# Will this change to a Trainium2 kernel pass its check?

The kernel runs 3 model parts in a row (gte, moonl, ernie) on the 8 cores of one Trainium2 chip. It is written with Tile and Bass and kept as a source tree under src/, which a build step joins into one file. The check builds it, runs it in the instruction-level simulator with the race detector on, and compares the outputs with a reference. The source before the change passes.

## The change

~~~diff
--- a/src/ernie/mlp.py
+++ b/src/ernie/mlp.py
@@ -14,6 +14,8 @@
             for t in range(8):
                 last = pe.matmul(out[:, f], w[:, t, f * 128 : f * 128 + 128], e.h2A[:, t, :], start=t == 0, stop=t == 7)
         last.then_inc(s.ep, 1)
+def pe_down(k):
+    pe, e, s = k.nc.tensor, k.e, k.s
     pe.wait_ge(s.eh, 2)
     y = k.bank.f32(7, 192).rearrange("p (t n) -> p t n", t=8)
     for m in range(8):
@@ -24,6 +26,8 @@
     act, e, s = k.nc.scalar, k.e, k.s
     act.wait_ge(s.ep, GATE)
     act.activation(e.eact[:], k.bank.f32(4, 72), ACT.Silu).then_inc(s.eh, 1)
+def act_part(k):
+    act, e, s = k.nc.scalar, k.e, k.s
     act.wait_ge(s.ep, DOWN)
     act.copy(e.epart[:], k.bank.f32(7, 192)).then_inc(s.ed, 1)
 def dve(k):
--- a/src/gte/side.py
+++ b/src/gte/side.py
@@ -77,11 +77,12 @@
 def dve_out(k):
     norms.ln_dve_out(k, 2, 3, k.g.cS[:], k.g.xgS[:], k.g.rsS[:], col(k, "gte_b_m"), ((k.g.y0S[:], slice(0, SIDE)),))
 def turned(k):
-    return k.bank.bf(3, 768, rows=(0, SIDE))
+    return k.bank.bf(6, 768, rows=(0, SIDE))
 def pe_rows(k):
     pe, s = k.nc.tensor, k.s
     pe.wait_ge(s.kev_a, len(keys.ON_ACT))
     pe.wait_ge(s.kev_d, len(keys.ON_DVE))
+    pe.wait_ge(s.fs, 2)
     pe.wait_ge(s.no, norms.Y0S)
     for t in range(6):
         last = pe.transpose(turned(k)[:, t * 128 : t * 128 + 128], k.g.y0S[:, t, :], k.c.id[:])
--- a/src/moonl/first.py
+++ b/src/moonl/first.py
@@ -70,7 +70,7 @@
         k.fill(1)
     last.then_inc(s.fd, 1)
     keys.pe(k, keys.REST)
-    k.fill(20)
+    k.fill(26)
     side.pe_rows(k)
 def act(k):
     act, m, s = k.nc.scalar, k.m, k.s
--- a/src/schedule.py
+++ b/src/schedule.py
@@ -83,8 +83,8 @@
     m_first.pool(k)
     e_oproj.pool(k)
     m_mlp.pool(k, (0, 1, 2))
+    m_rows.pool(k)
     e_mlp.pool(k)
-    m_rows.pool(k)
     m_rows.pool_done(k)
     for sem, sends in ((s.s_mpart, 3), (s.s_f2, 4), (s.sent, 17)):
         nc.gpsimd.wait_ge(sem, sends * SENT)
@@ -120,6 +120,7 @@
     e_oproj.pe(k)
     e_mlp.pe(k)
     m_rows.pe(k)
+    e_mlp.pe_down(k)
     e_mlp.finish_pe(k)
 def act(k):
     consts.act_loads(k)
@@ -146,6 +147,7 @@
     m_mlp.act_parts(k, (0, 1, 2))
     e_mlp.act(k)
     m_rows.act(k)
+    e_mlp.act_part(k)
     e_mlp.finish_act(k)
 def dve(k):
     k.pid_dve = k.nc.vector.partition_id()
@@ -175,11 +177,11 @@
     e_oproj.dve_rows(k)
     m_mlp.dve_own(k)
     e_oproj.dve_all(k)
-    e_mlp.dve(k)
     m_mlp.dve_sum(k)
     m_mlp.dve_last(k)
+    e_mlp.dve(k)
+    m_rows.dve(k)
     e_mlp.dve_part(k)
-    m_rows.dve(k)
     m_rows.dve_land(k)
     e_mlp.finish_dve(k)
 def run(tc, ins, outs):
~~~

## Review

The change splits the ernie mlp into pe_down and act_part, moves turned(k) from bank 3 to bank 6, and reorders the schedule. What order do pool and pe follow in src/schedule.py?

~~~text
$ cat -n src/schedule.py | sed -n '60,139p'
60	    consts.pool(k)
61	    g_qkv.pool_fill(k)
62	    g_turn.pool(k)
63	    g_qkv.pool(k, k.g.wkh, k.g.wk, "wk")
64	    g_qkv.pool(k, k.g.wqh, k.g.wq, "wq")
65	    exchange.hello(k)
66	    consts.pool_loads(k)
67	    attention.pool(k, k.ga)
68	    g_attn.pool(k)
69	    g_oproj.pool(k)
70	    m_reorder.pool(k)
71	    m_first.pool_clear(k)
72	    g_mlp.pool(k)
73	    m_inp.pool(k)
74	    m_proj.pool(k)
75	    m_lift.pool(k)
76	    g_rows.pool(k)
77	    g_side.pool_parts(k)
78	    attention.pool(k, k.ma)
79	    e_mlp.clear(k)
80	    g_side.pool_sum(k)
81	    m_attn.pool(k)
82	    m_oproj.pool(k)
83	    m_first.pool(k)
84	    e_oproj.pool(k)
85	    m_mlp.pool(k, (0, 1, 2))
86	    e_mlp.pool(k)
87	    m_rows.pool(k)
88	    m_rows.pool_done(k)
89	    for sem, sends in ((s.s_mpart, 3), (s.s_f2, 4), (s.sent, 17)):
90	        nc.gpsimd.wait_ge(sem, sends * SENT)
91	def pe(k):
92	    k.pid_pe = k.nc.tensor.partition_id()
93	    k.nc.tensor.wait_ge(k.s.ones, 1)
94	    warm.keep(k, 6, 7)
95	    g_turn.pe(k, (0, 1, 2))
96	    g_turn.pe_biases(k)
97	    g_turn.pe_tables(k)
98	    g_qkv.pe(k, 0)
99	    g_turn.pe(k, (3, 4))
100	    g_qkv.pe(k, 1)
101	    g_qkv.pe(k, 2)
102	    g_qkv.pe_values(k)
103	    g_attn.pe(k, k.ga)
104	    g_turn.pe_own(k)
105	    params.pe(k)
106	    g_oproj.pe(k)
107	    g_mlp.pe(k)
108	    m_inp.pe(k)
109	    m_proj.pe(k)
110	    g_rows.pe(k)
111	    g_side.pe_down(k)
112	    e_keys.pe(k, e_keys.EARLY)
113	    m_lift.pe(k)
114	    m_attn.pe(k, k.ma)
115	    m_oproj.pe(k)
116	    k.fill.give(m_mlp.steps(k))
117	    m_first.pe(k)
118	    e_qkv.pe(k)
119	    e_attn.pe(k)
120	    e_oproj.pe(k)
121	    e_mlp.pe(k)
122	    m_rows.pe(k)
123	    e_mlp.finish_pe(k)
124	def act(k):
125	    consts.act_loads(k)
126	    k.nc.scalar.preload_act_table_set("natural_log_exp_and_others")
127	    g_turn.act(k)
128	    g_qkv.act(k)
129	    attention.act(k, k.ga)
130	    g_turn.act_own(k)
131	    g_oproj.act(k)
132	    g_mlp.act(k)
133	    m_inp.act(k)
134	    m_proj.act(k)
135	    g_side.act_parts(k)
136	    e_keys.act(k, e_keys.EARLY)
137	    m_lift.act(k)
138	    attention.act(k, k.ma)
139	    m_oproj.act(k)
~~~

The lines showed pe ordering m_first, e_qkv, e_attn, e_oproj, e_mlp, m_rows, then finish_pe, and pool ordering e_mlp before m_rows. What do act and dve run after line 139?

~~~text
$ cat -n src/schedule.py | sed -n '139,215p'
139	    m_oproj.act(k)
140	    m_first.act(k)
141	    e_qkv.act(k)
142	    m_mlp.act_up(k, (0,))
143	    e_attn.act(k)
144	    m_mlp.act_up(k, (1, 2))
145	    e_oproj.act(k)
146	    m_mlp.act_parts(k, (0, 1, 2))
147	    e_mlp.act(k)
148	    m_rows.act(k)
149	    e_mlp.finish_act(k)
150	def dve(k):
151	    k.pid_dve = k.nc.vector.partition_id()
152	    g_turn.dve(k)
153	    g_qkv.dve(k)
154	    attention.dve(k, k.ga)
155	    params.dve(k)
156	    g_oproj.dve(k)
157	    g_mlp.dve(k)
158	    m_inp.dve(k)
159	    g_side.dve_hidden(k)
160	    m_proj.dve(k)
161	    g_rows.dve(k)
162	    e_keys.dve(k, e_keys.EARLY)
163	    m_lift.dve(k)
164	    attention.dve(k, k.ma)
165	    m_oproj.dve(k)
166	    m_first.dve(k)
167	    e_qkv.dve(k)
168	    g_side.dve_rows(k)
169	    m_mlp.dve_up(k, (0,))
170	    e_qkv.dve_turn(k)
171	    e_attn.dve(k)
172	    e_attn.dve_mix(k)
173	    m_mlp.dve_up(k, (1, 2))
174	    e_oproj.dve(k)
175	    e_oproj.dve_rows(k)
176	    m_mlp.dve_own(k)
177	    e_oproj.dve_all(k)
178	    e_mlp.dve(k)
179	    m_mlp.dve_sum(k)
180	    m_mlp.dve_last(k)
181	    e_mlp.dve_part(k)
182	    m_rows.dve(k)
183	    m_rows.dve_land(k)
184	    e_mlp.finish_dve(k)
185	def run(tc, ins, outs):
186	    nc = tc.nc
187	    k = SimpleNamespace(tc=tc, nc=nc, ins=ins, outs=outs, s=sems.make(tc), bank=arena.Banks(nc), tables=consts.tables(nc), fill=fill.Fill())
188	    k.c, k.g, k.m, k.e = (arena.place(nc, p) for p in (consts.PLAN, g_plan.PLAN, m_plan.PLAN, e_plan.PLAN))
189	    s = k.s
190	    k.ga, k.ma = g_attn.describe(k), m_attn.describe(k)
191	    placed = [t[:] for part in (k.c, k.g, k.m, k.e) for t in vars(part).values()] + [k.bank.all[:]]
192	    rows = {s.done0: k.g.land0[:], s.done1: k.m.land1[:]}
193	    done = {(sem, 1): [t] for sem, t in rows.items()} | {(s.done2, 2): [t for t in placed if all(t.tensor.name != r.tensor.name for r in rows.values())]}
194	    with tc.tile_critical(name="layers", done=done):
195	        for program in (sp, pool, pe, act, dve):
196	            program(k)
197	    out = outs[0][:, :].rearrange("(j r) d -> j r d", r=8)
198	    out1 = outs[1][:, :].rearrange("(i r) d -> i r d", r=8)
199	    with tc.If(k.pid == 0):
200	        for r in (0, 4):
201	            nc.sync.dma_start(out[16:80, r : r + 4], k.g.land0[0:64, r : r + 4])
202	        nc.sync.dma_start(out[0:16], k.g.land0[64:80])
203	        nc.sync.dma_start(out1[:, 0:4], k.m.land1[0:64])
204	    nc.scalar.dma_start(outs[2][:, :], k.e.erows[:])
205	    nc.scalar.dma_start(out1[:, 4:8], k.m.land1[64:128])
~~~

The pe list showed m_first.pe at line 117, directly after k.fill.give with m_mlp.steps. What does src/moonl/first.py do with k.fill before and after side.pe_rows, and which banks does it hold?

~~~text
$ cat -n src/moonl/first.py | sed -n '1,80p'
1	from src.common import exchange
2	from src.common.consts import col
3	from src.common.exchange import GOT
4	from src.common.isa import ALU, BF, F32, cast, spread
5	from src.common.norms import TABLES, rms_act, rms_pe
6	from src.common.stream import landed
7	from src.ernie import keys
8	from src.gte import side
9	from src.moonl.config import CFG, FIRST, HIDDEN
10	from src.moonl.inp import x
11	SLOT = (1, 0, 2, 3)
12	OWN = SLOT.index(0)
13	N = 8 * FIRST
14	COLS = len(SLOT) * FIRST
15	def normed(k):
16	    return k.m.hF[:, :, 0 : N // 2].bitcast(BF).rearrange("p b (t n) -> p b t n", t=8)
17	def residual(k):
18	    return k.m.hF[:, :, N // 2 : N // 2 + N]
19	def down(k):
20	    return k.bank.f32(6, 8 * COLS).rearrange("p (m b n) -> p b m n", m=8, b=len(SLOT))
21	def columns(ap):
22	    return ap.rearrange("p (t n) -> p t n", t=8)
23	def own(k):
24	    return columns(residual(k)[:, OWN])
25	def dve_residual(k, out):
26	    dve = k.nc.vector
27	    for a, b in ((0, 6), (6, 8)):
28	        dve.tensor_tensor(own(k)[:, a:b], out[:, a:b, 0:FIRST], x(k, a, b - 1)[:, :, 0:FIRST], op=ALU.add).then_inc(k.s.fx, 1)
29	def act_norm(k):
30	    act, m, s = k.nc.scalar, k.m, k.s
31	    act.wait_ge(s.fx, 2)
32	    rms_act(k, 2, 1, own(k), columns(m.fsq[:]), m.frs[:], k.bank.f32(6, FIRST), 8, k.c.eps[:, 1:2])
33	def pe_squares(k):
34	    rms_pe(k, 2, 1, columns(k.m.fsq[:]), k.bank.f32(6, FIRST), range(8))
35	def dve_norm(k):
36	    dve, m, s = k.nc.vector, k.m, k.s
37	    dve.wait_ge(s.fx, 2)
38	    dve.tensor_tensor(columns(m.fxg[:]), own(k), cast(col(k, "moonl_g_m"), FIRST), op=ALU.mult).then_inc(s.ng, 1)
39	    dve.wait_ge(s.ng, 4)
40	    dve.wait_ge(s.nr, 4)
41	    dve.tensor_tensor(normed(k)[:, OWN], columns(m.fxg[:]), spread(m.frs[:], 1, 8), op=ALU.mult).then_inc(s.fh, 1)
42	def pool_send(k):
43	    m, s = k.m, k.s
44	    k.nc.gpsimd.wait_ge(s.fh, 1)
45	    exchange.to_die(k, [(x, m.hF[:, SLOT.index(x)], m.hF[:, OWN], s.xf1) for x in range(1, 4)], s.sent)
46	def pool_clear(k):
47	    k.nc.gpsimd.wait_ge(k.s.op, 1)
48	    k.nc.gpsimd.memset(k.m.mwd[:, 5], 0.0).then_inc(k.s.mz, 1)
49	    k.nc.gpsimd.memset(k.m.land1[:].bitcast(F32), 0.0).then_inc(k.s.mz, 1)
50	def pe(k):
51	    pe, m, s = k.nc.tensor, k.m, k.s
52	    for name in ("mwg", "mwu", "mwd"):
53	        landed(k, pe, name)
54	    pe.wait_ge(s.fh, 1)
55	    pe.wait_ge(s.xf1, 3 * GOT)
56	    for w, b in ((m.mwg, 4), (m.mwu, 5)):
57	        if b == 5:
58	            keys.copied(k, pe, keys.LAST[-1])
59	        out = k.bank.f32(b, len(HIDDEN) * COLS).rearrange("p (f b n) -> p f b n", f=len(HIDDEN), b=len(SLOT))
60	        for f, first in enumerate(HIDDEN):
61	            for t in range(8):
62	                last = pe.matmul(out[:, f], w[:, t, first : first + 128], normed(k)[:, :, t, :], start=t == 0, stop=t == 7)
63	        last.then_inc(s.fg, 1)
64	    side.pe_squares(k)
65	    pe.wait_ge(s.fa, 2)
66	    out = k.bank.f32(6, 8 * COLS).rearrange("p (m c) -> p m c", m=8)
67	    for f in range(len(HIDDEN)):
68	        for i in range(8):
69	            last = pe.matmul(out[:, i], m.mwd[:, f, i * 128 : i * 128 + 128], m.fhid[:, f, :], start=f == 0 and i == 0, stop=f == len(HIDDEN) - 1 and i == 7)
70	        k.fill(1)
71	    last.then_inc(s.fd, 1)
72	    keys.pe(k, keys.REST)
73	    k.fill(20)
74	    side.pe_rows(k)
75	def act(k):
76	    act, m, s = k.nc.scalar, k.m, k.s
77	    keys.act(k, keys.LAST)
78	    act.preload_act_table(CFG.FUNC)
79	    side.act_squares(k)
80	    act.wait_ge(s.fg, 1)
~~~

The matmul at line 69 of first.py writes bank 6 through the view of line 66, and line 71 signals fd, so the moved turned(k) in bank 6 would overlay that sum. Who reads bank 6 afterwards, and which engine increments s.fs?

~~~text
$ cat -n src/moonl/first.py | sed -n '75,130p'
75	def act(k):
76	    act, m, s = k.nc.scalar, k.m, k.s
77	    keys.act(k, keys.LAST)
78	    act.preload_act_table(CFG.FUNC)
79	    side.act_squares(k)
80	    act.wait_ge(s.fg, 1)
81	    act.activation(m.fact[:], k.bank.f32(4, len(HIDDEN) * COLS), CFG.FUNC).then_inc(s.fa, 1)
82	    act.preload_act_table_set(TABLES)
83	    side.act_rstd(k)
84	    keys.act(k, keys.REST)
85	def dve(k):
86	    dve, m, s = k.nc.vector, k.m, k.s
87	    dve.wait_ge(s.fg, 2)
88	    dve.wait_ge(s.fa, 1)
89	    dve.tensor_tensor(m.fhid[:].rearrange("p f c -> p (f c)"), m.fact[:], k.bank.f32(5, len(HIDDEN) * COLS), op=ALU.mult).then_inc(s.fa, 1)
90	    dve.wait_ge(s.fd, 1)
91	    dve.tensor_copy(m.fpart[:].rearrange("p b (m n) -> p b m n", m=8), down(k)).then_inc(s.fp, 1)
92	    for j, x in enumerate((0, 1)):
93	        b = SLOT.index(x)
94	        dve.tensor_tensor(columns(m.fu[:, j]), columns(residual(k)[:, b]), down(k)[:, b], op=ALU.add).then_inc(s.fs, 1)
95	    flat = lambda ap: ap.rearrange("p j n -> p (j n)")
96	    side.dve_out(k)
97	    for x in range(1, 4):
98	        dve.wait_ge(s.fs, x + 1)
99	        dve.wait_ge((s.xp3_1, s.xp3_2, s.xp3_3)[x - 1], 2 * GOT if x == 3 else GOT)
100	        out = k.e.x6[:].rearrange("p j t n -> p (j t n)") if x == 3 else flat(m.fu[:])
101	        dve.tensor_tensor(out, flat(m.fu[:]), flat(m.frecv[:, x - 1]), op=ALU.add).then_inc(s.y3 if x == 3 else s.fs, 1)
102	def pool(k):
103	    m, s = k.m, k.s
104	    k.nc.gpsimd.wait_ge(s.fp, 1)
105	    two, three = SLOT.index(2), SLOT.index(3)
106	    exchange.to_die(k, [(1, m.frecv[:, 0], m.fpart[:, 0:2], s.xp3_1), (2, m.frecv[:, 1], m.fpart[:, two : three + 1], s.xp3_2),
107	                        (3, m.frecv[:, 2, 0], m.fpart[:, three], s.xp3_3), (3, m.frecv[:, 2, 1], m.fpart[:, two], s.xp3_3)], s.s_f2)
108	    side.pool_rows(k)
~~~

Before the change, src/gte/side.py placed turned(k) in bank 3, rows 0 to SIDE. What do pe_rows and its reader do, and which waits protect the copy?

~~~text
$ cat -n src/gte/side.py | sed -n '78,125p'
78	    norms.ln_dve_out(k, 2, 3, k.g.cS[:], k.g.xgS[:], k.g.rsS[:], col(k, "gte_b_m"), ((k.g.y0S[:], slice(0, SIDE)),))
79	def turned(k):
80	    return k.bank.bf(3, 768, rows=(0, SIDE))
81	def pe_rows(k):
82	    pe, s = k.nc.tensor, k.s
83	    pe.wait_ge(s.kev_a, len(keys.ON_ACT))
84	    pe.wait_ge(s.kev_d, len(keys.ON_DVE))
85	    pe.wait_ge(s.no, norms.Y0S)
86	    for t in range(6):
87	        last = pe.transpose(turned(k)[:, t * 128 : t * 128 + 128], k.g.y0S[:, t, :], k.c.id[:])
88	    last.then_inc(s.rwp, 1)
89	def dve_rows(k):
90	    dve, g, s = k.nc.vector, k.g, k.s
91	    dve.wait_ge(s.rwp, 2)
92	    dve.tensor_copy(g.rows[64:80], turned(k)).then_inc(s.rw, 1)
93	    dve.wait_ge(s.rw, 2)
94	    dve.tensor_copy(g.land0[:, 0, :], g.rows[:]).then_inc(s.rw, 1)
95	def pool_rows(k):
96	    k.nc.gpsimd.wait_ge(k.s.rw, 2)
97	    exchange.to_first(k, [k.g.land0[64:80, r, :] for r in range(8)], k.g.rows[64:80], k.s.l0)
~~~

The schedule showed m_mlp as the module whose steps fill the pe queue. Which waits and increments do those steps and its act, dve and pool parts have?

~~~text
$ cat -n src/moonl/mlp.py | sed -n '1,80p'
1	from src.common import exchange, mlp, norms
2	from src.common.exchange import GOT
3	from src.common.isa import ALU
4	from src.moonl.config import CFG
5	G0, D0, P0, U0 = 4, 5, 4, 6
6	def steps(k):
7	    pe, m, s = k.nc.tensor, k.m, k.s
8	    pe.wait_ge(s.no, norms.H2)
9	    pe.wait_ge(s.xx2, 3 * GOT)
10	    for g in range(len(CFG.GROUPS)):
11	        yield from mlp.up_steps(k, CFG, m.h2[:], m.mwg, m.mwu, g, G0)
12	    yield from mlp.down_steps(k, CFG, m.mhid, m.mwd, G0)
13	def act_up(k, groups, back=True):
14	    k.nc.scalar.preload_act_table(CFG.FUNC)
15	    for g in groups:
16	        mlp.up_act(k, CFG, k.m.mact, g, G0)
17	    if back:
18	        k.nc.scalar.preload_act_table_set(norms.TABLES)
19	def act_parts(k, runs):
20	    for j in runs:
21	        mlp.part_act(k, CFG, k.m.mpart, j, D0)
22	def dve_up(k, groups):
23	    for g in groups:
24	        mlp.up_dve(k, CFG, k.m.mact, k.m.mhid, g, G0)
25	def dve_own(k):
26	    mlp.own_dve(k, CFG, k.m.x2[:].rearrange("p t n -> p (t n)"), k.m.mu[:], D0)
27	def dve_sum(k):
28	    m, s = k.m, k.s
29	    mlp.sum_dve(k, CFG, m.mu[:], m.mrecv, m.mu[:], (s.xp2_1, s.xp2_2, s.xp2_3), U0 + 1)
30	def dve_last(k):
31	    dve, m, s = k.nc.vector, k.m, k.s
32	    x = CFG.ORDER[2]
33	    dve.wait_ge(s.su, U0 + 3)
34	    dve.wait_ge((s.xp2_1, s.xp2_2, s.xp2_3)[x - 1], GOT)
35	    dve.tensor_tensor(m.y1T[:].rearrange("p t n -> p (t n)"), m.mu[:], m.mrecv[:, x - 1], op=ALU.add).then_inc(s.y1, 1)
36	def pool(k, runs):
37	    m, s = k.m, k.s
38	    for j in runs:
39	        x = CFG.ORDER[j]
40	        k.nc.gpsimd.wait_ge(s.pt, P0 + j + 1)
41	        exchange.to_die(k, [(x, m.mrecv[:, x - 1], m.mpart[:, x - 1], (s.xp2_1, s.xp2_2, s.xp2_3)[x - 1])], s.s_mpart)
~~~

The lines of side.py showed a dve copy of turned(k) after rwp 2. The change passes 26 instead of 20 to k.fill, which line 187 of schedule.py makes from fill.Fill(). What does Fill do with the 26 steps that pass ahead of pe_rows?

~~~text
$ cat -n src/common/fill.py | sed -n '1,40p'
1	def run(steps):
2	    for _ in steps:
3	        pass
4	def some(steps, n):
5	    for _ in range(n):
6	        next(steps)
7	class Fill:
8	    def __init__(self):
9	        self.give(iter(()))
10	    def give(self, steps):
11	        self.steps, self.taken = steps, 0
12	    def __call__(self, n):
13	        for _ in range(n):
14	            self.taken += next(self.steps, self) is not self
15	    def beat(self, i, every):
16	        self(i % every == every - 1)
17	    def to(self, n):
18	        self(n - self.taken)
19	    def rest(self):
20	        run(self.steps)
~~~

The calls in moonl/mlp.py showed that up_steps and down_steps lie in src/common/mlp.py. Which banks do those steps write, and which waits stand in them that 26 steps could reach?

~~~text
$ cat -n src/common/mlp.py | sed -n '1,80p'
1	from src.common.isa import ALU
2	SLOTS = 4
3	def bank(k, cfg, b, j):
4	    n = SLOTS * cfg.TOK
5	    return k.bank.f32(b, n, at=j * n)
6	def whole(k, cfg, b, g):
7	    return k.bank.f32(b, len(cfg.GROUPS[g]) * SLOTS * cfg.TOK)
8	def out(k, cfg, slot):
9	    return k.bank.f32(cfg.DOWN + slot, cfg.KT * cfg.TOK)
10	def up_steps(k, cfg, xp, wg, wu, g, g0):
11	    pe, s = k.nc.tensor, k.s
12	    if g >= 2:
13	        pe.wait_ge(s.hd, g0 + g - 1)
14	    for w, b, sem in ((wg, g % 2, s.gt), (wu, 2 + g % 2, s.up)):
15	        for j, f in enumerate(cfg.GROUPS[g]):
16	            first = cfg.TILES[f]
17	            dst = bank(k, cfg, b, j).rearrange("p (s n) -> p s n", s=SLOTS)
18	            for t in range(cfg.KT):
19	                last = pe.matmul(dst, w[:, t, first : first + 128], xp[:, :, t, :], start=t == 0, stop=t == cfg.KT - 1)
20	                if t == cfg.KT - 1 and f == cfg.GROUPS[g][-1]:
21	                    last.then_inc(sem, 1)
22	                yield
23	def up_act(k, cfg, buf, g, g0):
24	    act, s = k.nc.scalar, k.s
25	    src = whole(k, cfg, g % 2, g)
26	    act.wait_ge(s.gt, g0 + g + 1)
27	    if g >= 2:
28	        act.wait_ge(s.hd, g0 + g - 1)
29	    act.activation(buf[:, g % 2, : src.shape[1]], src, cfg.FUNC).then_inc(s.ga, 1)
30	def up_dve(k, cfg, buf, hid, g, g0):
31	    dve, s = k.nc.vector, k.s
32	    src, tiles = whole(k, cfg, 2 + g % 2, g), cfg.GROUPS[g]
33	    dve.wait_ge(s.up, g0 + g + 1)
34	    dve.wait_ge(s.ga, g0 + g + 1)
35	    dst = hid[:, tiles[0] : tiles[-1] + 1, :].rearrange("p m n -> p (m n)")
36	    dve.tensor_tensor(dst, buf[:, g % 2, : src.shape[1]], src, op=ALU.mult).then_inc(s.hd, 1)
37	def down_steps(k, cfg, hid, wd, g0):
38	    pe, s = k.nc.tensor, k.s
39	    for slot in cfg.ORDER:
40	        ps = out(k, cfg, slot)
41	        for g, tiles in enumerate(cfg.GROUPS):
42	            if slot == cfg.ORDER[0]:
43	                pe.wait_ge(s.hd, g0 + (max(g + 1, len(cfg.GROUPS) - 1) if cfg.DOWN < 4 else g + 1))
44	            for f in tiles:
45	                for m in range(cfg.KT):
46	                    last = pe.matmul(ps[:, m * cfg.TOK : (m + 1) * cfg.TOK], wd[:, f, m * 128 : (m + 1) * 128], hid[:, f, slot * cfg.TOK : (slot + 1) * cfg.TOK],
47	                                     start=f == 0 and m == 0, stop=f == len(cfg.TILES) - 1 and m == cfg.KT - 1)
48	                    if f == len(cfg.TILES) - 1 and m == cfg.KT - 1:
49	                        last.then_inc(s.dn, 1)
50	                    yield
51	def part_act(k, cfg, part, j, d0):
52	    act, s = k.nc.scalar, k.s
53	    x = cfg.ORDER[j]
54	    act.wait_ge(s.dn, d0 + j + 1)
55	    act.copy(part[:, x - 1], out(k, cfg, x)).then_inc(s.pt, 1)
56	def own_dve(k, cfg, x, u, d0):
57	    k.nc.vector.wait_ge(k.s.dn, d0 + SLOTS)
58	    k.nc.vector.tensor_tensor(u, x, out(k, cfg, 0), op=ALU.add).then_inc(k.s.su, 1)
59	def sum_dve(k, cfg, x, recv, u, arrived, u0):
60	    dve, s = k.nc.vector, k.s
61	    for j in range(2):
62	        slot = cfg.ORDER[j]
63	        dve.wait_ge(arrived[slot - 1], 16)
64	        if u0 + j:
65	            dve.wait_ge(s.su, u0 + j)
66	        dve.tensor_tensor(u, u if j else x, recv[:, slot - 1], op=ALU.add).then_inc(s.su, 1)
~~~

The step functions take CFG from moonl/config.py. What are its GROUPS, ORDER and banks, and what are HIDDEN and FIRST?

~~~text
$ cat -n src/moonl/config.py | sed -n '1,40p'
1	from types import SimpleNamespace
2	from src.common.isa import ACT
3	KT, TOK = 8, 64
4	HIDDEN = [128 * f for f in range(5)] + [576]
5	GROUPS = [(0, 1), (2, 3), (4, 5)]
6	FIRST = 3
7	FUNC = ACT.Silu
8	SCALE = 0.132680694
9	BLOCKS = 4
10	CFG = SimpleNamespace(KT=KT, TOK=TOK, TILES=HIDDEN, GROUPS=GROUPS, FUNC=FUNC, DOWN=0, ORDER=(1, 3, 2, 0))
~~~

The pe list showed e_qkv.pe directly behind m_first.pe, so it is the next writer after turned(k). Which banks does src/ernie/qkv.py write, and behind which waits?

~~~text
$ cat -n src/ernie/qkv.py | sed -n '1,80p'
1	from src.common.consts import col
2	from src.common.isa import ACT, ALU, cast, spread
3	from src.common.norms import EH6, act_rstd
4	from src.common.stream import landed
5	from src.ernie.config import PROJ, SWAP
6	def act(k):
7	    act, e, s = k.nc.scalar, k.e, k.s
8	    act.wait_ge(s.y3, 1)
9	    act.activation(e.esq[:], e.x6[:], ACT.Square).then_inc(s.nq, 1)
10	    act.wait_ge(s.ns, 10)
11	    act_rstd(k, k.bank.f32(7, 6), 1024, k.c.eps[:, 1:2], 6, e.ers[:])
12	def pe(k):
13	    pe, e, s = k.nc.tensor, k.e, k.s
14	    pe.wait_ge(s.nq, 7)
15	    for t in range(8):
16	        last = pe.matmul(k.bank.f32(7, 6).rearrange("p (s n) -> p s n", s=2), k.c.ones[:], e.esq[:, :, t, :], start=t == 0, stop=t == 7)
17	    last.then_inc(s.ns, 1)
18	    k.fill(6)
19	    for name in ("ewk", "ewv", "ewq"):
20	        landed(k, pe, name)
21	    pe.wait_ge(s.no, EH6)
22	    ps = k.bank.f32(4, 60).rearrange("p (j s n) -> p j s n", j=10, s=2)
23	    for j in range(10):
24	        w, first = ((e.ewq, 128 * j), (e.ewk, 0), (e.ewv, 0))[max(0, j - 7)]
25	        for t in range(8):
26	            last = pe.matmul(ps[:, j], w[:, t, first : first + 128], e.eh6[:, :, t, :], start=t == 0, stop=t == 7)
27	            k.fill.beat(t, 5)
28	    last.then_inc(s.ep, 1)
29	    k.fill(3)
30	    pe.wait_ge(s.er, 1)
31	    pe.matmul(k.bank.f32(5, 54), k.c.swap_f[:], e.qk[:, 0:9].rearrange("p j n -> p (j n)"), start=True, stop=True).then_inc(s.ep, 1)
32	    k.fill(2)
33	def dve(k):
34	    dve, e, s = k.nc.vector, k.e, k.s
35	    dve.wait_ge(s.y3, 1)
36	    dve.tensor_tensor(e.exg[:], e.x6[:], spread(cast(col(k, "ernie_g_a"), 3), 1, 2), op=ALU.mult).then_inc(s.ng, 1)
37	    dve.wait_ge(s.ng, 7)
38	    dve.wait_ge(s.nr, 7)
39	    dve.tensor_tensor(e.eh6[:], e.exg[:], spread(e.ers[:].rearrange("p (s n) -> p s n", s=2), 2, 8), op=ALU.mult).then_inc(s.no, 1)
40	def dve_turn(k):
41	    dve, e, s = k.nc.vector, k.e, k.s
42	    dve.wait_ge(s.ep, PROJ)
43	    dve.tensor_copy(e.qk[:].rearrange("p j n -> p (j n)"), k.bank.f32(4, 60)).then_inc(s.er, 1)
44	    dve.wait_ge(s.er, 1)
45	    dve.tensor_scalar(e.et[:], e.qk[:, 0:9], k.c.ecs[:, 0:1], None, op0=ALU.mult).then_inc(s.er, 1)
46	    dve.wait_ge(s.er, 2)
47	    dve.wait_ge(s.ep, SWAP)
48	    dve.scalar_tensor_tensor(e.eq6[:].rearrange("p j n -> p (j n)"), k.bank.f32(5, 54), k.c.ecs[:, 1:2], e.et[:].rearrange("p j n -> p (j n)"), op0=ALU.mult, op1=ALU.add).then_inc(s.er, 1)
~~~

The pe list showed e_attn.pe after e_qkv.pe. Which banks does src/ernie/attn.py write and read, and behind which waits?

~~~text
$ cat -n src/ernie/attn.py | sed -n '1,80p'
1	from src.common.isa import ACT, ALU, AX, spread
2	from src.common.stream import landed
3	from src.ernie.config import COLS, LESS, MAXIMA, MIXED, NEW_LESS, NK, SCALE, SCORES, SEQ, SPLIT, SUMS
4	PARTS = ((6, 0, SPLIT), (7, SPLIT, NK - SPLIT))
5	def bank(k, part):
6	    b, _, n = PARTS[part]
7	    return k.bank.f32(b, COLS * n).rearrange("p (t c) -> p t c", c=COLS)
8	def pe(k):
9	    pe, e, s = k.nc.tensor, k.e, k.s
10	    pe.wait_ge(s.er, 3)
11	    new = k.bank.f32(5, COLS)
12	    for j in range(SEQ):
13	        q = e.eq6[:, 0:8, j]
14	        pe.matmul(new[:, 8 * j : 8 * j + 8], e.eq6[:, 8, j : j + 1].to_broadcast([128, 128]), q, start=j == 0, stop=j == SEQ - 1)
15	    for part, (_, first, n) in enumerate(PARTS):
16	        for t in range(n):
17	            k.fill(1)
18	            for j in range(SEQ):
19	                last = pe.matmul(bank(k, part)[:, t, 8 * j : 8 * j + 8], e.kT[:, 11 * j + first + t, :], e.eq6[:, 0:8, j], start=t == 0 and j == 0, stop=t == n - 1 and j == SEQ - 1)
20	        last.then_inc(s.ep, 1)
21	    k.fill(6)
22	    pe.wait_ge(s.em, 4)
23	    pe.transpose(k.bank.f32(4, 128, rows=(0, COLS)), e.m1[:], k.c.id_f[:]).then_inc(s.ep, 1)
24	    k.fill(4)
25	    pe.wait_ge(s.em, 6)
26	    for part, (_, _, n) in enumerate(PARTS):
27	        pe.matmul(bank(k, part), k.c.ones[:COLS, :], spread(e.dg[:], 1, n), start=False, stop=True, skip_group_check=True).then_inc(s.ep, 1)
28	    pe.matmul(new, k.c.ones[:COLS, :], e.dg[:], start=False, stop=True, skip_group_check=True).then_inc(s.ep, 1)
29	    k.fill(5)
30	    pe.wait_ge(s.ew, 2)
31	    for t in range(NK):
32	        last = pe.matmul(k.bank.f32(4, COLS), k.c.ones[:], e.pT[:, t, :], start=t == 0, stop=t == NK - 1)
33	    last.then_inc(s.ep, 1)
34	    landed(k, pe, "vc")
35	    for j in range(SEQ):
36	        k.fill(1)
37	        for t in range(NK):
38	            last = pe.matmul(k.bank.f32(6, COLS)[:, 8 * j : 8 * j + 8], e.vc[:, j, t, :], e.pT[:, t, 8 * j : 8 * j + 8], start=t == 0, stop=t == NK - 1)
39	    last.then_inc(s.ep, 1)
40	    k.fill.to(96)
41	def act(k):
42	    act, e, s = k.nc.scalar, k.e, k.s
43	    for part, (_, first, n) in enumerate(PARTS):
44	        act.wait_ge(s.ep, LESS[part])
45	        act.activation(e.pT[:, first : first + n, :], bank(k, part), ACT.Exp, scale=SCALE).then_inc(s.ew, 1)
46	    act.wait_ge(s.ep, NEW_LESS)
47	    act.activation(e.pn[:], k.bank.f32(5, COLS), ACT.Exp, scale=SCALE).then_inc(s.ew, 1)
48	def dve(k):
49	    dve, e, s = k.nc.vector, k.e, k.s
50	    for part, dst in enumerate((e.m1, e.m2)):
51	        dve.wait_ge(s.ep, SCORES[part])
52	        dve.tensor_reduce(dst[:], bank(k, part).rearrange("p t c -> p c t"), axis=AX.X, op=ALU.max).then_inc(s.em, 1)
53	    dve.wait_ge(s.em, 1)
54	    dve.tensor_tensor(e.m1[:], e.m1[:], k.bank.f32(5, COLS), op=ALU.max).then_inc(s.em, 1)
55	    dve.wait_ge(s.em, 3)
56	    dve.tensor_tensor(e.m1[:], e.m1[:], e.m2[:], op=ALU.max).then_inc(s.em, 1)
57	    dve.wait_ge(s.ep, MAXIMA)
58	    dve.tensor_reduce(e.m3[:], k.bank.f32(4, 128, rows=(0, COLS)), axis=AX.X, op=ALU.max).then_inc(s.em, 1)
59	    dve.wait_ge(s.em, 5)
60	    dve.tensor_scalar(e.dg[:], k.c.id[:COLS, :COLS], e.m3[:], -1.0, op0=ALU.mult, op1=ALU.mult).then_inc(s.em, 1)
61	def dve_mix(k):
62	    dve, e, s = k.nc.vector, k.e, k.s
63	    groups = lambda ap: ap.rearrange("p (j g) -> p j g", g=8)
64	    dve.wait_ge(s.ew, 3)
65	    dve.tensor_tensor(groups(e.pvn[:]), groups(e.pn[:]), spread(e.qk[:, 9, :], 2, 8), op=ALU.mult).then_inc(s.en, 1)
66	    dve.wait_ge(s.ep, SUMS)
67	    dve.tensor_tensor(e.tot[:], k.bank.f32(4, COLS), e.pn[:], op=ALU.add).then_inc(s.en, 1)
68	    dve.wait_ge(s.en, 2)
69	    dve.reciprocal(e.tot[:], e.tot[:]).then_inc(s.en, 1)
70	    dve.wait_ge(s.ep, MIXED)
71	    dve.tensor_tensor(e.pvn[:], k.bank.f32(6, COLS), e.pvn[:], op=ALU.add).then_inc(s.en, 1)
72	    dve.wait_ge(s.en, 4)
73	    dve.tensor_tensor(e.emix[:], e.pvn[:], e.tot[:], op=ALU.mult).then_inc(s.en, 1)
~~~

The attention lines showed that e_attn.pe opens bank 6 behind er 3, which dve_turn raises in three increments; fill steps 48 to 63 lie in bank 3. The change also moves the down product behind m_rows. Do other lines in src touch s.er, s.fs, s.eh, s.ed or s.ef?

~~~text
$ grep -rnE 's\.(er|fs|eh|ed|ef|rwa|y1|xf)\b' src
src/ernie/mlp.py:17:    pe.wait_ge(s.eh, 2)
src/ernie/mlp.py:26:    act.activation(e.eact[:], k.bank.f32(4, 72), ACT.Silu).then_inc(s.eh, 1)
src/ernie/mlp.py:28:    act.copy(e.epart[:], k.bank.f32(7, 192)).then_inc(s.ed, 1)
src/ernie/mlp.py:32:    dve.wait_ge(s.eh, 1)
src/ernie/mlp.py:33:    dve.tensor_tensor(e.ehid[:].rearrange("p f n -> p (f n)"), e.eact[:], k.bank.f32(5, 72), op=ALU.mult).then_inc(s.eh, 1)
src/ernie/mlp.py:36:    dve.wait_ge(s.ed, 1)
src/ernie/mlp.py:37:    dve.tensor_copy(e.parts[:, 0, :], e.epart[:]).then_inc(s.ef, 1)
src/ernie/mlp.py:48:    k.nc.gpsimd.wait_ge(s.ed, 1)
src/ernie/mlp.py:49:    exchange.to_first(k, [e.parts[:, r, :] for r in range(8)], e.epart[:], s.xf)
src/ernie/mlp.py:53:    pe.wait_ge(s.ef, 2)
src/ernie/mlp.py:54:    pe.wait_ge(s.xf, FIRST_GOT)
src/ernie/attn.py:10:    pe.wait_ge(s.er, 3)
src/ernie/qkv.py:30:    pe.wait_ge(s.er, 1)
src/ernie/qkv.py:43:    dve.tensor_copy(e.qk[:].rearrange("p j n -> p (j n)"), k.bank.f32(4, 60)).then_inc(s.er, 1)
src/ernie/qkv.py:44:    dve.wait_ge(s.er, 1)
src/ernie/qkv.py:45:    dve.tensor_scalar(e.et[:], e.qk[:, 0:9], k.c.ecs[:, 0:1], None, op0=ALU.mult).then_inc(s.er, 1)
src/ernie/qkv.py:46:    dve.wait_ge(s.er, 2)
src/ernie/qkv.py:48:    dve.scalar_tensor_tensor(e.eq6[:].rearrange("p j n -> p (j n)"), k.bank.f32(5, 54), k.c.ecs[:, 1:2], e.et[:].rearrange("p j n -> p (j n)"), op0=ALU.mult, op1=ALU.add).then_inc(s.er, 1)
src/ernie/oproj.py:49:    dve.tensor_copy(e.x2A[:, 0, :], e.ex2[:].rearrange("p t n -> p (t n)")).then_inc(s.ef, 1)
src/moonl/first.py:94:        dve.tensor_tensor(columns(m.fu[:, j]), columns(residual(k)[:, b]), down(k)[:, b], op=ALU.add).then_inc(s.fs, 1)
src/moonl/first.py:98:        dve.wait_ge(s.fs, x + 1)
src/moonl/first.py:101:        dve.tensor_tensor(out, flat(m.fu[:]), flat(m.frecv[:, x - 1]), op=ALU.add).then_inc(s.y3 if x == 3 else s.fs, 1)
src/moonl/mlp.py:35:    dve.tensor_tensor(m.y1T[:].rearrange("p t n -> p (t n)"), m.mu[:], m.mrecv[:, x - 1], op=ALU.add).then_inc(s.y1, 1)
src/moonl/rows.py:11:    pe.wait_ge(s.y1, 1)
src/moonl/rows.py:18:    k.nc.scalar.copy(k.m.mrows[:, 512:1024], half(k, 1)).then_inc(k.s.rwa, 1)
src/moonl/rows.py:25:    dve.wait_ge(s.rwa, 1)
src/moonl/rows.py:29:    k.nc.gpsimd.wait_ge(k.s.rwa, 1)
~~~

Does the changed kernel pass the check?

## Verdict

1. Altered: turned(k) moves to bank 6, six fill steps run earlier, the ernie down product and its copy follow m_rows, and the two sends swap.
2. Bank 6 before: first.py 91 and 94 read down(k) on vector; pe_rows waits fs 2, and Y0S comes later on vector.
3. Bank 6 after: e_attn writes it behind er 3 (attn.py 10). dve_turn raises that after g_side.dve_rows, schedule.py 168 and 170.
4. Fill: 6 + 26 = 32 steps precede pe_rows, in banks 0 and 2. e_qkv adds 6 + 10 + 3 + 2 = 21, giving 53, so bank 3 (from step 48) is now written before er 3. turned(k) has left it, and pe_rows waited for the key copies.
5. Tail: pe_down needs eh 2 from e_mlp.dve; m_rows needs y1 from dve_last. Each engine has these in a consistent order, so no cycle.
6. Weightiest: step 4, closed.

Forecast: passes.

## The check

~~~text
tile_stack_gte_moonl_ernie.py: 46 modules, 2117 lines
Relative error of output 0 in the simulator: 3.686e-03
Relative error of output 1 in the simulator: 6.474e-03
Relative error of output 2 in the simulator: 8.266e-03
1 passed
~~~

## What the pass rests on

The check passed with three relative errors below 1e-2, as the verdict said. The safety rests most on bank 6 for turned(k), since 26 fills bring the step count to 32 ahead of pe_rows and put steps 48 to 50 ahead of the er 1 wait. What does the check print with turned(k) back in bank 3?

Bank 6 keeps turned(k) out of the way of the fill. With bank 3, first.py leaves 32 steps taken and e_qkv adds 6 and 10, so fill(3) at qkv.py 29 runs steps 48 to 50, which are matmuls of the up product into bank 3. They stand ahead of the er 1 wait at line 30, and EH6 comes from e_qkv.dve, ahead of g_side.dve_rows on vector. Nothing read orders them behind the copy of turned(k), so the tensor writes should race with that vector read.

~~~diff
--- a/src/gte/side.py
+++ b/src/gte/side.py
@@ -77,7 +77,7 @@
 def dve_out(k):
     norms.ln_dve_out(k, 2, 3, k.g.cS[:], k.g.xgS[:], k.g.rsS[:], col(k, "gte_b_m"), ((k.g.y0S[:], slice(0, SIDE)),))
 def turned(k):
-    return k.bank.bf(6, 768, rows=(0, SIDE))
+    return k.bank.bf(3, 768, rows=(0, SIDE))
 def pe_rows(k):
     pe, s = k.nc.tensor, k.s
     pe.wait_ge(s.kev_a, len(keys.ON_ACT))
~~~

The race detector likely reports a RaceCondition on the PSUM banks between a tensor matmul of the m_mlp up product, from common/mlp.py line 19, and the vector copy of turned(k), side.py line 93.

~~~text
tile_stack_gte_moonl_ernie.py: 46 modules, 2117 lines
E   concourse.bass_interp.WorkerRaceCondition: Worker process crashed during simulation: 2 (exit code 1), 3 (exit code 1), 4 (exit code 1), 5 (exit code 1), 6 (exit code 1), 7 (exit code 1), 8 (exit code 1)
E   Worker 2 raised bass_rust.PsumBankConflict: PSUM bank conflict (core 1): PE WRITE(banks) and the earlier DVE READ(banks) both use PSUM bank 3, partitions 0-31, and nothing orders them: the earlier instruction is DVE instruction #150 and engine PE is only synchronized with DVE instructions through #149. Two engines may not access one 2048-byte PSUM bank within the same 32-partition quadrant at the same time, reads included and whether or not their bytes overlap (here partitions 0-15 on DVE and 0-127 on PE): the bank is one single-ported RAM per partition and the hardware does not arbitrate. On trn2 the NEFF runs to completion and NRT reports TRAINIUM_NC_ERROR_TYPE_PSUM_COLLISION (NRT_EXEC_COMPLETED_WITH_ERR, code 1004), a colliding read can return corrupted data and a colliding Activation or DVE write is mostly dropped; measured for every pairing of a PE write, an Activation read or write and a DVE read or write in one block, clean across quadrants and across banks. Order the two with a semaphore wait, or put them on different banks. (neuron-cc's scheduler fences such pairs, in a 
E   Prior Instruction I-10523 : DVE TensorCopy wait:S[rwp]>=2 out=[dt.bfloat16@timed_kernel/rows_144_set+49152:[[768, 16], [1, 768]]] in=[dt.bfloat16@banks_set+3072:[[8192, 16], [1, 768]]]  update:S[rw]++1 layer=timed_kernel
E   Current Instruction I-9378 :  PE Matmult out=[dt.float32@banks_set+1536:[[4096, 128], [1, 256]]] in=[dt.bfloat16@timed_kernel/h2_215_set:[[2048, 128], [512, 4], [1, 64]], dt.bfloat16@timed_kernel/mwu_180_set+256:[[5632, 128], [1, 128]]] start_tensor_calc=True stop_tensor_calc=False tile_size=(128, 128) tile_position=(0, 0)  layer=timed_kernel
E   Prior READ AP: PhysicalAccessPattern(ap=[[8192, 16], [1, 768]], offset=3072, dtype=dt.bfloat16, dynamic_ap_info=None, memref='banks', memsetref='banks_set', shape_register=None, bass_ap=None)
E   Current WRITE AP: PhysicalAccessPattern(ap=[[4096, 128], [1, 256]], offset=1536, dtype=dt.float32, dynamic_ap_info=None, memref='banks', memsetref='banks_set', shape_register=None, bass_ap=None)
E   Prior Instruction Traceback:
E     File "test_sim_stack_gte_moonl_ernie.py", line 1161, in test_tile_stack_gte_moonl_ernie
E       _rtest()
E     File "test_sim_stack_gte_moonl_ernie.py", line 867, in test_tile_stack_gte_moonl_ernie
E       _ret = tile_stack_gte_moonl_ernie_kernel(tc, ins, outs)
E     File "src/main.py:6, in tile_stack_gte_moonl_ernie_kernel
E       schedule__run(tc, ins, outs)
E     File "src/schedule.py:198, in schedule__run
E       program(k)
E     File "src/schedule.py:170, in schedule__dve
E       gte_side__dve_rows(k)
E     File "src/gte/side.py:93, in gte_side__dve_rows
E       dve.tensor_copy(g.rows[64:80], gte_side__turned(k)).then_inc(s.rw, 1)
E   Current Instruction Traceback:
E     File "test_sim_stack_gte_moonl_ernie.py", line 1161, in test_tile_stack_gte_moonl_ernie
E       _rtest()
E     File "test_sim_stack_gte_moonl_ernie.py", line 867, in test_tile_stack_gte_moonl_ernie
E       _ret = tile_stack_gte_moonl_ernie_kernel(tc, ins, outs)
E     File "src/main.py:6, in tile_stack_gte_moonl_ernie_kernel
E       schedule__run(tc, ins, outs)
E     File "src/schedule.py:198, in schedule__run
E       program(k)
E     File "src/schedule.py:118, in schedule__pe
E       ernie_qkv__pe(k)
E     File "src/ernie/qkv.py:29, in ernie_qkv__pe
E       k.fill(3)
E     File "src/common/fill.py:14, in __call__
E       self.taken += next(self.steps, self) is not self
E     File "src/moonl/mlp.py:11, in moonl_mlp__steps
E       yield from common_mlp__up_steps(k, moonl_config__CFG, m.h2[:], m.mwg, m.mwu, g, moonl_mlp__G0)
E     File "src/common/mlp.py:19, in common_mlp__up_steps
E       last = pe.matmul(dst, w[:, t, first : first + 128], xp[:, :, t, :], start=t == 0, stop=t == cfg.KT - 1)
E   (The other workers' errors are in this exception's `raised`, and on stderr.)
1 failed
~~~

## Why

The change passes with turned(k) of src/gte/side.py in bank 6, while the 26 fills in src/moonl/first.py bring fill steps for bank 3 ahead of the er 1 wait in src/ernie/qkv.py. After pe_rows, the next tensor write to bank 6 is in src/ernie/attn.py, behind er 3, which dve_turn raises after g_side.dve_rows. With turned(k) back in bank 3, worker 2 raised PsumBankConflict: a matmul from k.fill(3) at qkv.py 29 against the vector copy at side.py 93, with nothing ordering them. The runs do not isolate the fs wait or the reordered tail.

In these runs, the copy of turned(k) held where the next tensor write to its bank followed the er 3 wait, and failed where a fill step wrote that bank ahead of the er 1 wait.

Read before the verdict: src/schedule.py:60-139, src/schedule.py:139-215, src/moonl/first.py:1-80, src/moonl/first.py:75-130, src/gte/side.py:78-125, src/moonl/mlp.py:1-80, src/common/fill.py:1-40, src/common/mlp.py:1-80, src/moonl/config.py:1-40, src/ernie/qkv.py:1-80, src/ernie/attn.py:1-80.
